# Will this change to a Trainium2 kernel pass its check?

The kernel runs 3 model parts in a row (switch, bloom560, glmedge) on the 8 cores of one Trainium2 chip. It is written with Tile and Bass and kept as a source tree under src/, which a build step joins into one file. The check builds it, runs it in the instruction-level simulator with the race detector on, and compares the outputs with a reference. The source before the change passes.

## The change

~~~diff
--- a/src/bloom560/mlp.py
+++ b/src/bloom560/mlp.py
@@ -2,6 +2,7 @@
 from src.bloom560.outproj import HALVES
 from src.common.columns import turned
 from src.common.kernel import ACTF
+from src.common.order import finished
 BANKS = ((None, 2, 7, 3), (4, 5, 6, 3))
 def up(k, side, ready=None):
     nc, a, pe, act, s = k.nc, k.a, k.pe, k.act, k.nc.scalar
@@ -49,11 +50,13 @@
     return done
 def round_partial(k, half, tick):
     k.pe.wait(k.nc.vector, tick)
-    return k.dve(k.nc.vector.tensor_copy((k.a.pp_0, k.a.pp_1)[half][:], k.a.bank((2, 7)[half])))
+    k.dve(k.nc.vector.tensor_copy((k.a.pp_0, k.a.pp_1)[half][:], k.a.bank((2, 7)[half])), by=2)
+    finished(k, k.dve, f"pp_{half}", before=1)
 def round_own(k, half, tick):
     lo, hi = HALVES[half]
     k.pe.wait(k.nc.vector, tick)
-    return k.dve(k.nc.vector.tensor_copy((k.a.y1b_0, k.a.y1b_1)[half][:], k.a.ps[:, lo:hi]))
+    k.dve(k.nc.vector.tensor_copy((k.a.y1b_0, k.a.y1b_1)[half][:], k.a.ps[:, lo:hi]), by=2)
+    finished(k, k.dve, f"y1b_{half}", before=1)
 def add_partial(k, half):
     lo, hi = HALVES[half]
     return k.pe(k.nc.tensor.matmul(k.a.ps[:, lo:hi], k.a.ident[:], (k.a.pr_0, k.a.pr_1)[half][:], start=False, stop=True, skip_group_check=True))
--- a/src/bloom560/sections.py
+++ b/src/bloom560/sections.py
@@ -42,7 +42,9 @@
         load.load_up(k, (3,))
         load.load_row_biases(k)
         load.load_down(k, range(4))
+        glm_load.load_gate(k, range(EARLIER))
         attention.attention(k)
+EARLIER = 3
 def project(k):
     nc = k.nc
     with section(
@@ -53,12 +55,10 @@
     ):
         touch(k, pe="wo2 wu2_0 wu2_1 wu2_2 wu2_3 wd2_0 wd2_1", act="hid2", dve="z3 h3t x3r")
         rest(k, "mix2")
-        glm_load.load_gate_up(k)
+        glm_load.load_gate(k, range(EARLIER, 8))
         outproj.begin(k)
         warm(k, 2, 4)
         ticks = outproj.project(k)
-        k.pe.wait(nc.sync, ticks[-1])
-        glm_load.load_down(k)
         ready = outproj.norm(k, ticks)
         finished(k, k.act, "h3t")
         finished(k, k.dve, "h3t")
@@ -66,6 +66,9 @@
             biased = outproj.row_bias(k, 1, lo)
         kept = glm_front.keep_rows(k, k.pe(biased))
         gelu = mlp.up(k, 0, ready)
+        k.act.wait(nc.sync, gelu[0])
+        glm_load.load_up(k)
+        glm_load.load_down(k)
         k.dve.wait(nc.tensor, kept)
         mlp.down(k, 0, 0, range(EARLY), gelu)
 EARLY = 6
@@ -73,9 +76,9 @@
     nc, v = k.nc, k.nc.vector
     with section(
         k, "bloom_neighbour",
-        pe="ps h3p hid2 hr2 wu2_0 wu2_1 wu2_2 wu2_3 wd2_0 wd2_1 wd2_2 wd2_3 part2 sum3",
+        pe="ps h3p hid2 hr2 wu2_0 wu2_1 wu2_2 wu2_3 wd2_0 wd2_1 wd2_2 wd2_3",
         act="colv w3u",
-        dve="ps colv w3g part2 x3r hid2",
+        dve="ps colv w3g",
     ):
         gate, up = glm_mlp.Fold(k, k.a.w3g), glm_mlp.Fold(k, k.a.w3u)
         gate.multiply(on_dve=True)
@@ -88,8 +91,8 @@
         finished(k, k.dve, "pq3")
         up.multiply(range(2))
         glm_front.add_kept(k, sums)
+        finished(k, k.dve, "part2", "x3r", "hid2", "hr2")
         mlp.round_partial(k, 0, mlp.down(k, 1, 0, range(4, FT), stop=True))
-        finished(k, k.dve, "pp_0")
         mlp.down(k, 1, 1, range(8), start=True)
 def rows(k):
     with section(
@@ -103,7 +106,7 @@
         finished(k, k.dve, "z4")
         up.multiply(range(2, 8))
         mlp.round_partial(k, 1, mlp.down(k, 1, 1, range(8, FT), stop=True))
-        finished(k, k.dve, "pp_1", "ps")
+        finished(k, k.dve, "ps")
         up.add(range(2), done=2)
         mlp.down(k, 0, 0, range(EARLY, FT))
 def feed(k):
@@ -114,7 +117,7 @@
     ):
         rest(k, "z4")
         mlp.round_own(k, 0, mlp.add_partial(k, 0))
-        finished(k, k.dve, "y1b_0", "ps")
+        finished(k, k.dve, "ps")
         glm_mlp.Fold(k, k.a.w3u).add(range(2, 8), done=8)
         mlp.down(k, 0, 1, range(10))
 
--- a/src/common/order.py
+++ b/src/common/order.py
@@ -13,8 +13,8 @@
             self.seen[engine] = tick
     def reset(self):
         self.n, self.seen = 0, {}
-def finished(k, counter, *names):
-    k.early.setdefault((counter.sem, counter.n), []).extend(getattr(k.a, x)[:] for x in names)
+def finished(k, counter, *names, before=0):
+    k.early.setdefault((counter.sem, counter.n - before), []).extend(getattr(k.a, x)[:] for x in names)
 @contextmanager
 def section(k, name, **uses):
     counters = dict(pe=k.pe, act=k.act, dve=k.dve, pool=k.pool)
--- a/src/common/warm.py
+++ b/src/common/warm.py
@@ -8,7 +8,7 @@
     for name in pe.split():
         nc.tensor.matmul(k.a.bank(bank)[0:1, 0:1], column(name), k.a.zeros[:, 0:1], start=True, stop=True)
     for names, eng, c, row in ((act, nc.scalar, k.act, 0), (dve, nc.vector, k.dve, 32)):
-        cells = [column(name) for name in names.split()] + [k.a.bank(spare)[row : row + 1, 0:1]]
+        cells = [column(name) for name in names.split()] + ([] if spare is None else [k.a.bank(spare)[row : row + 1, 0:1]])
         for cell in cells:
             rows = slice(0, 128) if cell.shape[0] == 128 else slice(row, row + 1)
             last = eng.activation(cell, k.a.zeros[rows, 0:1], ACTF.Copy) if eng is nc.scalar else eng.memset(cell, 0.0)
--- a/src/glmedge/front.py
+++ b/src/glmedge/front.py
@@ -1,5 +1,7 @@
 from src.common.kernel import ACTF, ALU
 from src.common.norm import mean_square
+from src.common.order import finished
+from src.common.warm import touch
 from src.bloom560.outproj import HALVES
 from src.glmedge.config import EPS, R
 def constants(k):
@@ -29,6 +31,7 @@
     for half, (c, tick) in enumerate(copied):
         c.wait(nc.tensor, tick)
         ticks.append(pe(nc.tensor.matmul(a.bank((6, 3)[half])[0:64, :], a.sum3[:], a.part2[:, 512 * half : 512 * half + 512], start=True, stop=True)))
+    finished(k, pe, "part2", "sum3")
     for half, (eng, c, copy) in enumerate(engines[::-1]):
         pe.wait(eng, ticks[half])
         c(copy(a.pq3[32:64, 512 * half : 512 * half + 512], a.bank((6, 3)[half])[32:64, :]))
@@ -40,6 +43,7 @@
         k.dve(v.tensor_tensor(a.x3r[0:32, lo:hi], a.bank((6, 3)[half])[0:32, :], a.x3r[0:32, lo:hi], op=ALU.add))
 def normalize(k):
     nc, a, v, s, dve, act = k.nc, k.a, k.nc.vector, k.nc.scalar, k.dve, k.act
+    touch(k, act="gate3 r3", dve="y1r z4", spare=None)
     for i, (lo, hi) in enumerate(HALVES):
         dve.wait(s, dve(v.tensor_tensor(a.y1r[0:32, lo:hi], a.x3r[0:32, lo:hi], a.prq3[0:32, lo:hi], op=ALU.add)))
         squared = act(mean_square(nc, s, a.gate3[0:32, 0:512], a.y1r[0:32, lo:hi], R, a.r3[0:32, i : i + 1]))
--- a/src/glmedge/load.py
+++ b/src/glmedge/load.py
@@ -1,10 +1,12 @@
-def load_gate_up(k):
-    st, a = k.stream, k.a
-    for name, tile in (("gate", a.w3g), ("up", a.w3u)):
-        w = k.ins[f"glmedge_w_{name}"][:, :].rearrange("(h p k) f -> h p k f", h=2, p=128)
-        for h in range(2):
-            for k0 in range(0, 8, 2):
-                st.load(tile, tile[:, h, k0 : k0 + 2, :], w[h, :, k0 : k0 + 2, :])
+def load_pieces(k, name, tile, pieces):
+    w = k.ins[f"glmedge_w_{name}"][:, :].rearrange("(h p k) f -> h p k f", h=2, p=128)
+    for i in pieces:
+        h, rows = i // 4, slice(2 * (i % 4), 2 * (i % 4) + 2)
+        k.stream.load(tile, tile[:, h, rows, :], w[h, :, rows, :])
+def load_gate(k, pieces):
+    load_pieces(k, "gate", k.a.w3g, pieces)
+def load_up(k):
+    load_pieces(k, "up", k.a.w3u, range(8))
 def load_down(k):
     w = k.ins["glmedge_w_down"][:, :].rearrange("(p k) f -> p k f", p=128)
     for i in range(6):
--- a/src/glmedge/mlp.py
+++ b/src/glmedge/mlp.py
@@ -59,8 +59,8 @@
             last = nc.tensor.matmul(out, a.hid3[:, m, :], a.wd3[:, m, cols], start=m == 0, stop=m == FT - 1)
         eng, c, copy = (nc.scalar, k.act, nc.scalar.copy) if n % 2 else (nc.vector, k.dve, nc.vector.tensor_copy)
         pe.wait(eng, pe(last))
-        c(copy(getattr(a, f"part3_{n}")[:], out))
-        finished(k, c, f"part3_{n}")
+        c(copy(getattr(a, f"part3_{n}")[:], out), by=2)
+        finished(k, c, f"part3_{n}", before=1)
 def rows(n):
     return slice(32 * (n // 2), 32 * (n // 2) + 16)
 def pieces(k):
@@ -75,6 +75,6 @@
     tick = k.pe(nc.tensor.matmul(total(k, n), a.same16[:], getattr(a, f"parts3_{n}")[:], start=False, stop=True))
     eng, c, copy = (nc.scalar, k.act, nc.scalar.copy) if n % 2 else (nc.vector, k.dve, nc.vector.tensor_copy)
     k.pe.wait(eng, tick)
-    c(copy(getattr(a, f"y2_{n}")[rows(n), :], total(k, n)))
-    finished(k, c, f"y2_{n}")
+    c(copy(getattr(a, f"y2_{n}")[rows(n), :], total(k, n)), by=2)
+    finished(k, c, f"y2_{n}", before=1)
 
--- a/src/glmedge/sections.py
+++ b/src/glmedge/sections.py
@@ -14,7 +14,6 @@
         bloom_mlp.down(k, 0, 1, range(10, FT))
         bloom_mlp.round_own(k, 1, bloom_mlp.add_partial(k, 1))
         finished(k, k.pe, "hid2", "pr_1", "wd2_2", "wd2_3")
-        finished(k, k.dve, "y1b_1")
         mlp.down(k, mlp.gate_up(k, turned))
 def finish(k):
     with section(k, "glm_sum", pe="ps same16 parts3_0 parts3_1 parts3_2 parts3_3 parts3_4 pick3 y1b_0 y1b_1", act="ps", dve="ps"):
--- a/src/schedule.py
+++ b/src/schedule.py
@@ -32,8 +32,8 @@
             to.swap([(a.prq3[0:32, :], a.pq3[32:64, :])])
             to.swap([(a.pr_0[:], a.pp_0[:])])
             bloom.rows(k)
+            to.gather(a.x4n[:], a.z4[1:32:2, :], repeat="R j f -> S (R j) f")
             to.swap([(a.pr_1[:], a.pp_1[:])])
-            to.gather(a.x4n[:], a.z4[1:32:2, :], repeat="R j f -> S (R j) f")
             bloom.feed(k)
             to.move(y1.moves(0))
         on_rank0(k, y0.store)
~~~

## Review

The diff adds a before parameter to finished in src/common/order.py and passes by=2 to counters. Question: how do the counter, finished and section in src/common/order.py turn a tick into a wait or a release?

~~~text
$ cat -n src/common/order.py | sed -n '1,70p'
1	from contextlib import contextmanager
2	class Counter:
3	    def __init__(self, tc, name, engine):
4	        self.sem, self.engine, self.n = tc.alloc_semaphore(name), engine, 0
5	        self.seen = {}
6	    def __call__(self, ins, by=1):
7	        ins.then_inc(self.sem, by)
8	        self.n += by
9	        return self.n
10	    def wait(self, engine, tick):
11	        if tick > self.seen.get(engine, 0):
12	            engine.wait_ge(self.sem, tick)
13	            self.seen[engine] = tick
14	    def reset(self):
15	        self.n, self.seen = 0, {}
16	def finished(k, counter, *names):
17	    k.early.setdefault((counter.sem, counter.n), []).extend(getattr(k.a, x)[:] for x in names)
18	@contextmanager
19	def section(k, name, **uses):
20	    counters = dict(pe=k.pe, act=k.act, dve=k.dve, pool=k.pool)
21	    for c in counters.values():
22	        c.reset()
23	    k.stream.reset()
24	    k.early, done = {}, {}
25	    with k.tc.tile_critical(name=name, done=done):
26	        yield
27	        for which, names in uses.items():
28	            c = counters[which]
29	            assert c.n, (name, which)
30	            done.setdefault((c.sem, c.n), []).extend(getattr(k.a, x)[:] for x in names.split())
31	        for key, tensors in (*k.early.items(), *k.stream.done.items()):
32	            done.setdefault(key, []).extend(tensors)
~~~

src/common/order.py lines 16-32 show that finished stores names under the pair of semaphore and count, and section merges these with stream.done at its end, resetting every counter at its start. The diff splits the weight loads and calls k.stream.load in src/glmedge/load.py. Question: how does the stream count loads, and under which semaphore values are the loaded tiles released?

~~~text
$ cat -n src/common/stream.py | sed -n '1,60p'
1	RING = 12
2	class Stream:
3	    def __init__(self, tc):
4	        self.queue = tc.nc.sync
5	        self.ring = [tc.alloc_semaphore(f"load{i}") for i in range(RING)]
6	        self.next, self.counts, self.done = 0, [0] * RING, {}
7	    def reset(self):
8	        self.counts, self.done = [0] * RING, {}
9	    def load(self, tensor, out, in_):
10	        i = self.next
11	        self.next = (i + 1) % RING
12	        sem = self.ring[i]
13	        if self.counts[i]:
14	            self.queue.wait_ge(sem, self.counts[i])
15	        self.queue.dma_start(out=out, in_=in_).then_inc(sem, 16)
16	        self.counts[i] += 16
17	        self.done.setdefault((sem, self.counts[i]), []).append(tensor[:])
18	        return sem, self.counts[i]
19	def bunch(k, loads):
20	    for _, out, in_ in loads:
21	        k.nc.scalar.dma_start(out=out, in_=in_).then_inc(k.bunch, 16)
22	    ticket = k.bunch, 16 * len(loads)
23	    k.stream.done.setdefault(ticket, []).extend(tensor[:] for tensor, _, _ in loads)
24	    return ticket
25	def landed(engine, *tickets):
26	    for sem, count in tickets:
27	        engine.wait_ge(sem, count)
28	def rest(k, name):
29	    k.stream.load(getattr(k.a, name), k.a.first_column(name)[64:65, :], k.ins["bloom560_b_o"][0:1].unsqueeze(0))
~~~

src/common/stream.py lines 1-18 show a ring of 12 semaphores, each load whose semaphore already has a count waiting on that count before issue, and the done list keyed by semaphore and count. The diff moves three gate loads to bloom_attention and the up and down loads within bloom_outproj. Question: which tiles do the sections of src/bloom560/sections.py use, declare and release, and what is ahead of each load?

~~~text
$ cat -n src/bloom560/sections.py | sed -n '1,80p'
1	from src.bloom560 import attention, front, load, mlp, outproj, prepare
2	from src.bloom560.config import FT
3	from src.common.kernel import ACTF
4	from src.common.norm import LN_EXP
5	from src.common.order import finished, section
6	from src.common.stream import rest
7	from src.common.warm import touch, warm
8	from src.glmedge import front as glm_front
9	from src.glmedge import load as glm_load
10	from src.glmedge import mlp as glm_mlp
11	from src.switch import combine
12	def begin(k):
13	    with section(
14	        k, "bloom_norm",
15	        pe="ps comb back_in ident z2 zeros vrows vquads wraw2 ba2 wext2 bx2",
16	        act="ps zeros y0b mv2 z2t",
17	        dve="ps y0b st2 mv2 z2 cols bias2",
18	    ):
19	        touch(k, pe="comb", act="z2t", dve="y0b z2")
20	        k.act.wait(k.nc.scalar, k.act(k.nc.scalar.activation(k.a.y0b[:, 767:768], k.a.zeros[:, 0:1], ACTF.Copy)))
21	        rest(k, "back")
22	        load.load_up(k, (2,))
23	        warm(k, 4, 4)
24	        ticks = combine.combine(k)
25	        summed = prepare.bias_sums(k)
26	        front.norm(k, *ticks)
27	        finished(k, k.dve, "z2t")
28	        prepare.biases(k, summed)
29	def attend(k):
30	    with section(
31	        k, "bloom_attention",
32	        pe="ps ident wqkv2 zall2_0 zall2_1 zall2_2 zall2_3 vt2 qa2 qb2 k2 p2 pt2 v2 nat2 zeros",
33	        act="ps zeros bias2 qa2 vt2 v2 s2 negm2 p2 pt2 mix2",
34	        dve="ps bias2 qa2 qb2 k2 v2 alibi2 negm2 s2 pt2 rec2 nat2 mix2",
35	        pool="pick3 sum3",
36	    ):
37	        glm_front.constants(k)
38	        touch(k, pe="wqkv2", act="qa2 vt2 v2 p2", dve="k2 qb2 s2 mix2")
39	        prepare.pad(k)
40	        warm(k, 3, 4)
41	        rest(k, "z2t")
42	        load.load_up(k, (3,))
43	        load.load_row_biases(k)
44	        load.load_down(k, range(4))
45	        attention.attention(k)
46	def project(k):
47	    nc = k.nc
48	    with section(
49	        k, "bloom_outproj",
50	        pe="ps zeros ones brow2 ident y0b got2 wo2 z3 hid2 wu2_0 wu2_1 wu2_2 wu2_3 wd2_0 wd2_1",
51	        act="ps zeros mv2 shift2 z3 colv hid2 cols",
52	        dve="ps st2 mv2 shift2 z3 colv x3r",
53	    ):
54	        touch(k, pe="wo2 wu2_0 wu2_1 wu2_2 wu2_3 wd2_0 wd2_1", act="hid2", dve="z3 h3t x3r")
55	        rest(k, "mix2")
56	        glm_load.load_gate_up(k)
57	        outproj.begin(k)
58	        warm(k, 2, 4)
59	        ticks = outproj.project(k)
60	        k.pe.wait(nc.sync, ticks[-1])
61	        glm_load.load_down(k)
62	        ready = outproj.norm(k, ticks)
63	        finished(k, k.act, "h3t")
64	        finished(k, k.dve, "h3t")
65	        for lo, _ in outproj.HALVES:
66	            biased = outproj.row_bias(k, 1, lo)
67	        kept = glm_front.keep_rows(k, k.pe(biased))
68	        gelu = mlp.up(k, 0, ready)
69	        k.dve.wait(nc.tensor, kept)
70	        mlp.down(k, 0, 0, range(EARLY), gelu)
71	EARLY = 6
72	def neighbour(k):
73	    nc, v = k.nc, k.nc.vector
74	    with section(
75	        k, "bloom_neighbour",
76	        pe="ps h3p hid2 hr2 wu2_0 wu2_1 wu2_2 wu2_3 wd2_0 wd2_1 wd2_2 wd2_3 part2 sum3",
77	        act="colv w3u",
78	        dve="ps colv w3g part2 x3r hid2",
79	    ):
80	        gate, up = glm_mlp.Fold(k, k.a.w3g), glm_mlp.Fold(k, k.a.w3u)
~~~

The diff also exchanges the order of a gather and a swap in src/schedule.py. Question: in which order does src/schedule.py run sections, swaps, gathers and moves?

~~~text
$ cat -n src/schedule.py | sed -n '1,70p'
1	from concourse import mybir
2	from src.bloom560 import sections as bloom
3	from src.common.exchange import Blocks, Rows, exchange, on_rank0, relay
4	from src.glmedge import mlp as glm_mlp
5	from src.glmedge import sections as glm
6	from src.switch import sections as switch
7	from src.switch.fallback import fallback, read_flag
8	HEADS, ROWS = "R p S t -> S p R t", "R (S j) a f -> S (R j) a f"
9	def run(k):
10	    a = k.a
11	    y0, y1 = Rows(k, [a.y0b], k.outs[0]), Rows(k, [a.y1b_0, a.y1b_1], k.outs[1])
12	    y2 = Blocks(k, glm_mlp.pieces(k), a.y2all, k.outs[2])
13	    with k.tc.manual_schedule():
14	        switch.attend(k)
15	        exchange(k, [(a.got1a[0:64], a.mix1a[0:64]), (a.got1b[64:128], a.mix1b[64:128])], rearrange=HEADS)
16	        switch.dispatch(k)
17	        exchange(k, [(a.sent_in[:], a.sent[:])], rearrange=ROWS, sizes=dict(j=16))
18	        switch.expert(k)
19	        exchange(k, [(a.back_in[:], a.back[:])], rearrange=ROWS, sizes=dict(j=16))
20	        fallback(k, read_flag(k))
21	        bloom.begin(k)
22	        quarters = enumerate((a.zall2_0, a.zall2_1, a.zall2_2, a.zall2_3))
23	        exchange(k, [(out[:].rearrange("p r k t -> p r (k t)"), a.z2t[:, b, :, :].rearrange("p k t -> p (k t)")) for b, out in quarters], repeat="R p f -> S p R f")
24	        bloom.attend(k)
25	        y0.own()
26	        exchange(k, [(a.got2[:], a.mix2[:])], rearrange=HEADS)
27	        bloom.project(k)
28	        outs = [a.h3p[:], a.prq3[0:32, :], a.pr_0[:], a.x4n[:], a.pr_1[:], *(every for _, every, _ in y0.moves() + y1.moves(0))]
29	        with relay(k, outs) as to:
30	            to.swap([(a.h3p[:], a.h3t[:])], y0.moves())
31	            bloom.neighbour(k)
32	            to.swap([(a.prq3[0:32, :], a.pq3[32:64, :])])
33	            to.swap([(a.pr_0[:], a.pp_0[:])])
34	            bloom.rows(k)
35	            to.swap([(a.pr_1[:], a.pp_1[:])])
36	            to.gather(a.x4n[:], a.z4[1:32:2, :], repeat="R j f -> S (R j) f")
37	            bloom.feed(k)
38	            to.move(y1.moves(0))
39	        on_rank0(k, y0.store)
40	        on_rank0(k, lambda: y1.store(0))
41	        glm.feed(k)
42	        on_rank0(k, y1.own)
43	        parts = [(getattr(a, f"parts3_{n}")[:], getattr(a, f"part3_{n}")[:]) for n in range(len(glm_mlp.PIECES))]
44	        last = lambda: (glm.finish(k), y2.own())
45	        exchange(k, parts, y1.moves(1), lambda: y1.store(1), last, y2.moves(), rearrange="R (S j) f -> S (R j) f", sizes=dict(j=16))
46	        on_rank0(k, y2.store, mybir.EngineType.Activation)
~~~

src/bloom560/sections.py lines 42-45 show where the first three gate pieces now go, in bloom_attention, and lines 56-61 the old places. The files do not show where w3g, w3u and wd3 lie. Question: where are w3g, w3u, wd3, y1r, gate3 and wqkv2 placed in memory?

~~~text
$ grep -rnE 'w3g|w3u|\bwd3\b|\bgate3\b|wqkv2|\by1r\b' src
src/bloom560/sections.py:32:        pe="ps ident wqkv2 zall2_0 zall2_1 zall2_2 zall2_3 vt2 qa2 qb2 k2 p2 pt2 v2 nat2 zeros",
src/bloom560/sections.py:38:        touch(k, pe="wqkv2", act="qa2 vt2 v2 p2", dve="k2 qb2 s2 mix2")
src/bloom560/sections.py:77:        act="colv w3u",
src/bloom560/sections.py:78:        dve="ps colv w3g part2 x3r hid2",
src/bloom560/sections.py:80:        gate, up = glm_mlp.Fold(k, k.a.w3g), glm_mlp.Fold(k, k.a.w3u)
src/bloom560/sections.py:98:        act="colv w3u r3 gate3 y1r",
src/bloom560/sections.py:99:        dve="colv w3u x3r prq3 y1r r3",
src/bloom560/sections.py:101:        up = glm_mlp.Fold(k, k.a.w3u)
src/bloom560/sections.py:113:        dve="w3u colv",
src/bloom560/sections.py:118:        glm_mlp.Fold(k, k.a.w3u).add(range(2, 8), done=8)
src/bloom560/plan.py:6:    **stack(WQ2, ("wraw2", [3, 6, 128], BF), ("wqkv2", [6, 3, 128], BF), end=A0),
src/bloom560/prepare.py:31:            out = a.wqkv2[0:43, t - 1, :, :]
src/bloom560/prepare.py:34:            scaled = act(s.activation(a.wqkv2[:, t, :, :], a.wraw2[:, :, t, :], ACTF.Copy, scale=columns.six(a, "bloom560_g_a", t)))
src/bloom560/qkv.py:15:            last = nc.tensor.matmul(out, a.wqkv2[:, t, m, :], self.z[b][:, :, t, :], start=t == 0, stop=t == KIN - 1)
src/switch/sections.py:118:        act="ps zeros colv hc relu1 eo back wraw2 wqkv2",
src/switch/sections.py:119:        dve="ps colv cnt ncmax flag hc relu1 hid1 eo back alibi2 wqkv2 wext2",
src/glmedge/sections.py:8:        pe="ps w3g w3u x4n x4 hid3 wd3 ident",
src/glmedge/sections.py:9:        act="ps gate3 x4",
src/glmedge/sections.py:10:        dve="ps gate3 hid3",
src/glmedge/mlp.py:37:    for i, w in enumerate((a.w3g, a.w3u)):
src/glmedge/mlp.py:48:                gate = act(s.activation(a.gate3[:, lo:hi], a.bank(3 + first // 4)[:, 0 : hi - lo], ACTF.Silu))
src/glmedge/mlp.py:51:                ticks.append(dve(v.tensor_tensor(hid[:, lo:hi], a.gate3[:, lo:hi], a.bank(5 + first // 4)[:, 0 : hi - lo], op=ALU.mult)))
src/glmedge/mlp.py:59:            last = nc.tensor.matmul(out, a.hid3[:, m, :], a.wd3[:, m, cols], start=m == 0, stop=m == FT - 1)
src/glmedge/front.py:44:        dve.wait(s, dve(v.tensor_tensor(a.y1r[0:32, lo:hi], a.x3r[0:32, lo:hi], a.prq3[0:32, lo:hi], op=ALU.add)))
src/glmedge/front.py:45:        squared = act(mean_square(nc, s, a.gate3[0:32, 0:512], a.y1r[0:32, lo:hi], R, a.r3[0:32, i : i + 1]))
src/glmedge/front.py:53:    return dve(v.tensor_scalar_mul(a.z4[0:32, :], a.y1r[0:32, :], a.r3[0:32, 0:1]))
src/glmedge/plan.py:4:    **stack(W0 + 16_384, ("w3g", [2, 8, 768], BF), ("w3u", [2, 8, 768], BF), end=WU2),
src/glmedge/plan.py:5:    **stack(WO2, ("wd3", [6, 2048], BF), end=A0),
src/glmedge/plan.py:9:    **stack(A0 + 10_752, ("y1r", [1024], BF)),
src/glmedge/plan.py:11:    **stack(A0 + 30_208, ("hid3", [6, 128], BF), ("gate3", [768], F32), ("x4", [8, 128], BF), ("junk3", [512], BF), end=A0 + 38_400),
src/glmedge/load.py:3:    for name, tile in (("gate", a.w3g), ("up", a.w3u)):
src/glmedge/load.py:11:        k.stream.load(k.a.wd3, k.a.wd3[:, i, :], w[:, i, :])
~~~

src/schedule.py lines 28-38 show the relay and the order of swaps, and src/bloom560/sections.py lines 74-80 the start of bloom_neighbour. The diff drops part2 and sum3 from its pe list and part2, x3r and hid2 from its dve list; hid2 stays under pe. Question: which operations in the remaining lines read those tiles and after which counts do the releases stand?

~~~text
$ cat -n src/bloom560/sections.py | sed -n '80,125p'
80	        gate, up = glm_mlp.Fold(k, k.a.w3g), glm_mlp.Fold(k, k.a.w3u)
81	        gate.multiply(on_dve=True)
82	        gate.add()
83	        mlp.pick_rows(k, 0)
84	        gelu = mlp.up(k, 1)
85	        nc.scalar.preload_act_table_set(LN_EXP)
86	        sums = glm_front.sum_rows(k, mlp.rows_down(k, mlp.pick_rows(k, 1, gelu)), lambda: mlp.down(k, 1, 0, range(4), gelu, start=True))
87	        finished(k, k.act, "ps", "hid2", "cols", "part2", "pq3")
88	        finished(k, k.dve, "pq3")
89	        up.multiply(range(2))
90	        glm_front.add_kept(k, sums)
91	        mlp.round_partial(k, 0, mlp.down(k, 1, 0, range(4, FT), stop=True))
92	        finished(k, k.dve, "pp_0")
93	        mlp.down(k, 1, 1, range(8), start=True)
94	def rows(k):
95	    with section(
96	        k, "bloom_rows",
97	        pe="ps hid2 wd2_1 wd2_2 wd2_3",
98	        act="colv w3u r3 gate3 y1r",
99	        dve="colv w3u x3r prq3 y1r r3",
100	    ):
101	        up = glm_mlp.Fold(k, k.a.w3u)
102	        glm_front.normalize(k)
103	        finished(k, k.dve, "z4")
104	        up.multiply(range(2, 8))
105	        mlp.round_partial(k, 1, mlp.down(k, 1, 1, range(8, FT), stop=True))
106	        finished(k, k.dve, "pp_1", "ps")
107	        up.add(range(2), done=2)
108	        mlp.down(k, 0, 0, range(EARLY, FT))
109	def feed(k):
110	    with section(
111	        k, "bloom_mlp",
112	        pe="ps ident hid2 pr_0 wd2_0 wd2_1 wd2_2",
113	        dve="w3u colv",
114	    ):
115	        rest(k, "z4")
116	        mlp.round_own(k, 0, mlp.add_partial(k, 0))
117	        finished(k, k.dve, "y1b_0", "ps")
118	        glm_mlp.Fold(k, k.a.w3u).add(range(2, 8), done=8)
119	        mlp.down(k, 0, 1, range(10))
~~~

src/glmedge/plan.py lines 4-11 give w3g and w3u one stack from W0 plus 16384 ending at WU2, and wd3 from WO2 with end=A0; src/bloom560/plan.py line 6 gives wraw2 and wqkv2 from WQ2 with end=A0. The lines for gate3 and y1r lie there too. Question: what do all the plans define for the bases, and which tiles overlap the new early writes?

~~~text
$ grep -rnE 'stack\(|^[A-Z0-9_, ]+ = .*[0-9]|def stack|tile_critical|\.pool|bank\(self|manual_schedule' src
src/bloom560/config.py:1:D, DIN, F = 1024, 768, 2048
src/bloom560/config.py:2:KT, KIN, FT = D // 128, DIN // 128, F // 128
src/bloom560/config.py:3:EPS = 1e-5
src/bloom560/config.py:4:BIG = 1.0e30
src/bloom560/sections.py:71:EARLY = 6
src/bloom560/mlp.py:5:BANKS = ((None, 2, 7, 3), (4, 5, 6, 3))
src/bloom560/plan.py:5:    **stack(WO2, ("wo2", [8, 1024], BF)),
src/bloom560/plan.py:6:    **stack(WQ2, ("wraw2", [3, 6, 128], BF), ("wqkv2", [6, 3, 128], BF), end=A0),
src/bloom560/plan.py:7:    **stack(WU2 + 16_384, ("wext2", [3, 6, 128], BF), end=WU2 + 21_504),
src/bloom560/plan.py:8:    **stack(W0 + 40_960, ("s2", [2, 1024], F32), ("p2", [2, 1024], BF), ("pt2", [2, 1024], BF), end=W0 + 57_344),
src/bloom560/plan.py:9:    **stack(W0 + 57_344, ("alibi2", [2, 1024], F32), end=WU2),
src/bloom560/plan.py:10:    **stack(
src/bloom560/plan.py:15:    **stack(A0 + 22_016, *((f"zall2_{b}", [8, 6, 32], BF) for b in range(4)), ("mix2", [8, 128], BF), ("got2", [8, 128], BF)),
src/bloom560/plan.py:16:    **stack(A0 + 4608, ("h3p", [8, 128], BF), ("pp_0", [512], BF), ("pp_1", [512], BF), ("pr_0", [512], BF), ("pr_1", [512], BF), end=A0 + 22_016),
src/bloom560/plan.py:17:    **stack(A0 + 22_016, ("hid2", [32, 128], BF), ("h3t", [8, 128], BF), ("z3", [1024], BF)),
src/bloom560/plan.py:18:    **stack(A0 + 38_944, ("y1b_0", [512], BF), ("y1b_1", [512], BF), ("brow2", [2, 1024], BF), end=A0 + 45_088),
src/bloom560/plan.py:19:    **stack(
src/bloom560/outproj.py:6:HALVES = ((0, 512), (512, 1024))
src/bloom560/prepare.py:7:    return k.pool(g.memset(a.wext2[:, :, 4:6, :], 0.0))
src/bloom560/prepare.py:15:    a, g, v, s, pool, dve, act = k.a, k.nc.gpsimd, k.nc.vector, k.nc.scalar, k.pool, k.dve, k.act
src/bloom560/qkv.py:4:Q, K, V, TURNED = range(4)
src/bloom560/qkv.py:13:        out = a.bank(self.banks[m])[:, 256 * b : 256 * b + 256].rearrange("p (r j) -> p r j", r=8)
src/bloom560/qkv.py:20:        cols, bank, head_a, head_b = slice(512 * c, 512 * c + 512), a.bank(self.banks[m]), slice(0, 64), slice(64, 128)
src/bloom560/qkv.py:37:        vt = a.bank(self.banks[TURNED], dtype=BF)[:, 0:512]
src/switch/experts.py:46:    k.pool.wait(nc.tensor, zeros)
src/switch/config.py:1:T, D, F, E = 1024, 768, 1536, 8
src/switch/config.py:2:KT = D // 128
src/switch/config.py:3:FT = F // 128
src/switch/config.py:4:EPS = 1e-6
src/switch/config.py:5:SLOTS = 176
src/switch/config.py:6:WINDOW = 32
src/switch/sections.py:22:        k.pool.wait(nc.tensor, first)
src/switch/sections.py:56:        k.pool.wait(nc.tensor, got_w[qkv.K])
src/switch/sections.py:58:        k.pool.wait(nc.tensor, got_w[qkv.Q])
src/switch/sections.py:69:        ones = k.pool(nc.gpsimd.memset(a.v1[:, :, :, 64:65], 1.0))
src/switch/sections.py:71:        k.pool.wait(nc.gpsimd, k.pool(nc.gpsimd.memset(a.got1a[:], 0.0)))
src/switch/sections.py:72:        k.pool.wait(nc.gpsimd, k.pool(nc.gpsimd.memset(a.wo1[64:128, 4:8, :], 0.0)))
src/switch/sections.py:79:        k.pool.wait(nc.vector, first)
src/switch/sections.py:84:        k.pool.wait(nc.tensor, got_w[qkv.V])
src/switch/sections.py:124:        tail = k.pool(nc.gpsimd.memset(a.hid1[:, :, experts.SLOTS :], 0.0))
(113 lines in all)
~~~

src/glmedge/plan.py line 4 and src/bloom560/plan.py lines 8-9 put w3g below s2, p2 and pt2 at W0 plus 40960, while w3u shares with them. The output was cut before the switch plan and bases. Question: which tiles lie at W0 plus 16384 to 40960?

~~~text
$ grep -rnE 'W0|WU2\b|WO2|WQ2|A0\b|^    +\("?[a-z0-9_]+", \[|^    \*|^        \*' src
src/bloom560/plan.py:1:from src.common.arena import A0, BF, F32, W0, WO2, WQ2, WU2, stack
src/bloom560/plan.py:3:    **{f"wu2_{c}": (WU2 + at, [2, 2048], BF) for c, at in enumerate((0, 8192, 24_576, 32_768))},
src/bloom560/plan.py:4:    **{f"wd2_{c}": (at, [4, 1024], BF) for c, at in enumerate((WU2 + 40_960, WU2 + 49_152, W0, W0 + 8192))},
src/bloom560/plan.py:5:    **stack(WO2, ("wo2", [8, 1024], BF)),
src/bloom560/plan.py:6:    **stack(WQ2, ("wraw2", [3, 6, 128], BF), ("wqkv2", [6, 3, 128], BF), end=A0),
src/bloom560/plan.py:7:    **stack(WU2 + 16_384, ("wext2", [3, 6, 128], BF), end=WU2 + 21_504),
src/bloom560/plan.py:8:    **stack(W0 + 40_960, ("s2", [2, 1024], F32), ("p2", [2, 1024], BF), ("pt2", [2, 1024], BF), end=W0 + 57_344),
src/bloom560/plan.py:9:    **stack(W0 + 57_344, ("alibi2", [2, 1024], F32), end=WU2),
src/bloom560/plan.py:10:    **stack(
src/bloom560/plan.py:11:        A0,
src/bloom560/plan.py:12:        ("y0b", [768], BF), ("z2", [768], BF), ("z2t", [4, 6, 32], BF), ("qa2", [1024], BF), ("qb2", [1024], BF), ("k2", [1024], BF),
src/bloom560/plan.py:13:        ("vt2", [1024], BF), ("v2", [8, 2, 65], BF), ("nat2", [4, 64], BF), end=A0 + 22_016,
src/bloom560/plan.py:15:    **stack(A0 + 22_016, *((f"zall2_{b}", [8, 6, 32], BF) for b in range(4)), ("mix2", [8, 128], BF), ("got2", [8, 128], BF)),
src/bloom560/plan.py:16:    **stack(A0 + 4608, ("h3p", [8, 128], BF), ("pp_0", [512], BF), ("pp_1", [512], BF), ("pr_0", [512], BF), ("pr_1", [512], BF), end=A0 + 22_016),
src/bloom560/plan.py:17:    **stack(A0 + 22_016, ("hid2", [32, 128], BF), ("h3t", [8, 128], BF), ("z3", [1024], BF)),
src/bloom560/plan.py:18:    **stack(A0 + 38_944, ("y1b_0", [512], BF), ("y1b_1", [512], BF), ("brow2", [2, 1024], BF), end=A0 + 45_088),
src/bloom560/plan.py:19:    **stack(
src/bloom560/plan.py:20:        A0 + 47_136,
src/bloom560/plan.py:21:        ("colv", [70], F32), ("ba2", [6], BF), ("bx2", [6], BF), ("negm2", [16], F32), ("rec2", [8], F32), ("bias2", [4], F32), ("st2", [4, 6], F32), ("mv2", [2], F32), ("shift2", [1], F32), end=A0 + 48_160,
src/switch/plan.py:1:from src.common.arena import A0, BF, F32, I32, W0, WU2, stack
src/switch/plan.py:3:E0 = W0
src/switch/plan.py:4:N0 = WU2 + 37_376
src/switch/plan.py:6:    **stack(E0, ("w_e_gate", [6, 1536], BF), ("w_e_up", [6, 1536], BF), ("w_e_down", [12, 768], BF), end=WU2),
src/switch/plan.py:7:    **stack(N0, ("w_raw", [3, 6, 192], BF), ("six", [1032], BF), ("eight", [1024], BF), end=N0 + 11_520),
src/switch/plan.py:8:    **stack(N0 + 11_520, ("wo1", [8, 768], BF), end=WU2 + 65_536),
src/switch/plan.py:9:    **stack(WU2 + 28_672, ("xo", [768], BF)),
src/switch/plan.py:10:    **stack(WU2 + 30_720, ("bias_a", [1920], BF), ("bias_b", [1408], BF), end=N0),
src/switch/plan.py:11:    **stack(A0, ("x1all", [8, 768], BF), ("h1t", [6, 1024], BF)),
src/switch/plan.py:12:    **stack(A0, ("s1", [2, 1024], F32), ("p1", [2, 1024], BF), ("nat1", [4, 64], BF)),
src/switch/plan.py:13:    **stack(WU2 + 24_576, ("pt1", [2, 1024], BF)),
src/switch/plan.py:14:    **stack(A0 + 45_088, ("qf1", [1024], BF), end=A0 + 48_160),
src/switch/plan.py:15:    **stack(A0 + 24_576, ("qa1", [1024], BF), ("k1", [1024], BF), ("v1", [8, 2, 65], BF), ("qb1", [512], BF), ("mix1a", [8, 128], BF), ("got1a", [8, 128], BF)),
src/switch/plan.py:16:    **stack(A0 + 22_016, ("mix1b", [8, 64], BF)),
src/switch/plan.py:17:    **stack(A0 + 42_016, ("got1b", [8, 64], BF)),
src/switch/plan.py:18:    **stack(
src/switch/plan.py:19:        A0 + 35_872,
src/switch/plan.py:20:        ("sel", [2, 128], BF), ("comb", [2, 128], BF), ("compact", [2, 256], BF), ("expand", [2, 2, 128], BF),
src/switch/plan.py:21:        ("sent_in", [2, 768], BF), ("back_in", [2, 768], BF),
src/switch/plan.py:23:    **stack(WU2 + 21_504, ("junk_v", [768], BF), ("junk_s", [768], BF)),
src/switch/plan.py:24:    **stack(
(82 lines in all)
~~~

The plan lines show that the gate tile overlaps w_e_gate, w_e_up and w_e_down of src/switch/plan.py line 6, and that src/bloom560/plan.py line 17 puts h3t and z3 near gate3. The new touch in normalize writes 128 rows. Question: where do z4, r3, prq3, x3r and x4n lie in the glmedge plan?

~~~text
$ cat -n src/glmedge/plan.py | sed -n '1,30p'
1	from src.common.arena import A0, BF, F32, W0, WO2, WU2, stack
2	from src.glmedge.config import PIECES
3	PLAN = {
4	    **stack(W0 + 16_384, ("w3g", [2, 8, 768], BF), ("w3u", [2, 8, 768], BF), end=WU2),
5	    **stack(WO2, ("wd3", [6, 2048], BF), end=A0),
6	    **stack(A0 + 22_016, *((f"{name}_{n}", [p.stop - p.start], BF) for name in ("part3", "parts3") for n, p in enumerate(PIECES))),
7	    **stack(A0 + 1536, ("z4", [1024], BF)),
8	    **stack(A0 + 10_752, ("part2", [1024], BF), ("x3r", [1024], F32), ("pq3", [1024], BF), ("prq3", [1024], BF), ("hr2", [16, 32], BF), end=A0 + 22_016),
9	    **stack(A0 + 10_752, ("y1r", [1024], BF)),
10	    **stack(WU2 + 24_576, ("y2all", [2048], BF), *((f"y2_{n}", [p.stop - p.start], BF) for n, p in enumerate(PIECES))),
11	    **stack(A0 + 30_208, ("hid3", [6, 128], BF), ("gate3", [768], F32), ("x4", [8, 128], BF), ("junk3", [512], BF), end=A0 + 38_400),
12	    **stack(A0 + 45_088, ("x4n", [1024], BF)),
13	    **stack(A0 + 38_400, ("r3", [2], F32), end=A0 + 38_944),
14	    **stack(A0 + 48_160, ("pick3", [16], BF), ("sum3", [64], BF)),
15	}
~~~

The same touch takes names and, with spare None, no bank cell. Question: what does touch in src/common/warm.py write for each name, what does it count, and can it run with an empty pe list or leave a write unordered against the following ones?

~~~text
$ cat -n src/common/warm.py | sed -n '1,40p'
1	from src.common.kernel import ACTF
2	def warm(k, bank, n):
3	    out = k.a.bank(bank) if isinstance(bank, int) else bank
4	    for _ in range(n):
5	        k.nc.tensor.matmul(out, k.a.zeros[:, 0:128], k.a.zeros[:], start=True, stop=True)
6	def touch(k, pe="", act="", dve="", bank=7, spare=6):
7	    nc, column = k.nc, k.a.first_column
8	    for name in pe.split():
9	        nc.tensor.matmul(k.a.bank(bank)[0:1, 0:1], column(name), k.a.zeros[:, 0:1], start=True, stop=True)
10	    for names, eng, c, row in ((act, nc.scalar, k.act, 0), (dve, nc.vector, k.dve, 32)):
11	        cells = [column(name) for name in names.split()] + [k.a.bank(spare)[row : row + 1, 0:1]]
12	        for cell in cells:
13	            rows = slice(0, 128) if cell.shape[0] == 128 else slice(row, row + 1)
14	            last = eng.activation(cell, k.a.zeros[rows, 0:1], ACTF.Copy) if eng is nc.scalar else eng.memset(cell, 0.0)
15	        c.wait(eng, c(last))
16	    return k.dve.n
~~~

The diff changes mlp rounding and the wait gelu[0] that now gates w3u and wd3. Question: in src/bloom560/mlp.py, which engine and count do up, down, round_partial and pick_rows use, and does gelu[0] come after the last read of wo2?

~~~text
$ cat -n src/bloom560/mlp.py | sed -n '1,62p'
1	from src.bloom560.config import FT, KT
2	from src.bloom560.outproj import HALVES
3	from src.common.columns import turned
4	from src.common.kernel import ACTF
5	BANKS = ((None, 2, 7, 3), (4, 5, 6, 3))
6	def up(k, side, ready=None):
7	    nc, a, pe, act, s = k.nc, k.a, k.pe, k.act, k.nc.scalar
8	    x, ticks = (a.h3t, a.h3p)[side], []
9	    for g, number in enumerate(BANKS[side]):
10	        first = number is None
11	        out = [a.bank(3 + m)[:, 0:128] if first else a.bank(number)[:, 128 * m : 128 * m + 128] for m in range(4)]
12	        if (side, g) == (0, 3):
13	            act.wait(nc.tensor, ticks[0])
14	        steps = [(m, t) for m in range(4) for t in range(KT)]
15	        for m, t in sorted(steps, key=lambda step: step[1]) if first else steps:
16	            if first:
17	                ready[t][0].wait(nc.tensor, ready[t][1])
18	            w = getattr(a, f"wu2_{t // 2}")
19	            last = nc.tensor.matmul(out[m], w[:, t % 2, 512 * g + m : 512 * g + 512 : 4], x[:, t, :], start=t == 0, stop=t == KT - 1)
20	        pe.wait(s, pe(last))
21	        for m in range(4):
22	            last = s.activation(a.hid2[:, FT * side + 4 * g + m, :], out[m], ACTF.Gelu_apprx_tanh, bias=turned(a, "bloom560_b_up", 4 * m + g))
23	        ticks.append(act(last))
24	    return ticks
25	def down(k, side, half, tiles, ticks=None, start=False, stop=False):
26	    nc, a, (lo, hi) = k.nc, k.a, HALVES[half]
27	    out = a.bank((2, 7)[half]) if side else a.ps[:, lo:hi]
28	    for m in tiles:
29	        if ticks:
30	            k.act.wait(nc.tensor, ticks[m // 4])
31	        w = getattr(a, f"wd2_{m // 4}")
32	        last = nc.tensor.matmul(out, a.hid2[:, FT * side + m, :], w[:, m % 4, lo:hi], start=start and m == 0, stop=stop and m == FT - 1, skip_group_check=not side)
33	    return k.pe(last)
34	def pick_rows(k, side, ticks=None):
35	    v, a, picked, cols = k.nc.vector, k.a, [], slice(16 * side, 16 * side + 16)
36	    for i, tick in enumerate(ticks or [0]):
37	        n = 4 if ticks else FT
38	        k.act.wait(v, tick)
39	        picked.append(k.dve(v.tensor_copy(a.hr2[:, n * i : n * i + n, cols], a.hid2[:, FT * side + n * i : FT * side + n * i + n, 1:32:2])))
40	    return picked
41	def rows_down(k, picked):
42	    nc, a, done = k.nc, k.a, []
43	    for half, (lo, hi) in enumerate(HALVES):
44	        for m in range(FT):
45	            k.dve.wait(nc.tensor, picked[m // 4])
46	            out, w = a.bank(4 + half)[32 * (m % 4) : 32 * (m % 4) + 32, :], getattr(a, f"wd2_{m // 4}")
47	            last = nc.tensor.matmul(out, a.hr2[:, m, :], w[:, m % 4, lo:hi], start=m < 4, stop=m >= FT - 4)
48	        done.append(k.pe(last))
49	    return done
50	def round_partial(k, half, tick):
51	    k.pe.wait(k.nc.vector, tick)
52	    return k.dve(k.nc.vector.tensor_copy((k.a.pp_0, k.a.pp_1)[half][:], k.a.bank((2, 7)[half])))
53	def round_own(k, half, tick):
54	    lo, hi = HALVES[half]
55	    k.pe.wait(k.nc.vector, tick)
56	    return k.dve(k.nc.vector.tensor_copy((k.a.y1b_0, k.a.y1b_1)[half][:], k.a.ps[:, lo:hi]))
57	def add_partial(k, half):
58	    lo, hi = HALVES[half]
59	    return k.pe(k.nc.tensor.matmul(k.a.ps[:, lo:hi], k.a.ident[:], (k.a.pr_0, k.a.pr_1)[half][:], start=False, stop=True, skip_group_check=True))
~~~

In src/bloom560/mlp.py lines 16-23 gelu[0] follows matmuls that wait on ready. src/common/warm.py line 15 makes touch advance the act and dve counts in normalize. Question: does Fold in src/glmedge/mlp.py rely on absolute counts or on section-local ticks that this shifts, and which engines write w3u and which copies produce part3 and y2?

~~~text
$ cat -n src/glmedge/mlp.py | sed -n '1,80p'
1	from src.common.arena import BF
2	from src.common.columns import eight
3	from src.common.kernel import ACTF, ALU
4	from src.common.order import finished
5	from src.glmedge.config import FT, KT, PIECES
6	BANKS = (2, 7, 3, 4, 5)
7	class Fold:
8	    def __init__(self, k, w):
9	        self.k, self.w, self.ticks = k, w, {}
10	    def multiply(self, tiles=range(KT), on_dve=False):
11	        k, s, v, w = self.k, self.k.nc.scalar, self.k.nc.vector, self.w
12	        for t in tiles:
13	            x, g = w[:, 0, t, :], eight(k.a, "glmedge_g_m", t)
14	            self.ticks[t] = (k.dve, k.dve(v.tensor_scalar_mul(x, x, g))) if on_dve else (k.act, k.act(s.activation(x, x, ACTF.Copy, scale=g)))
15	    def add(self, tiles=range(KT), done=0):
16	        k, v, w = self.k, self.k.nc.vector, self.w
17	        for t in tiles:
18	            if t >= done:
19	                counter, tick = self.ticks[t]
20	                counter.wait(v, tick)
21	            last = v.scalar_tensor_tensor(w[:, 0, t, :], w[:, 1, t, :], eight(k.a, "glmedge_g_m", t, 1), w[:, 0, t, :], op0=ALU.mult, op1=ALU.add)
22	        k.dve(last)
23	def turn(k):
24	    nc, a, act = k.nc, k.a, k.act
25	    ticks = []
26	    for half, bank in enumerate((5, 6)):
27	        out = a.bank(bank, dtype=BF)[:, 0:512]
28	        for t in range(4):
29	            last = nc.tensor.transpose(out[:, 128 * t : 128 * t + 128], a.x4n[:, 4 * half + t :: KT], a.ident[:])
30	        k.pe.wait(nc.scalar, k.pe(last))
31	        ticks.append(act(nc.scalar.copy(a.x4[:, 4 * half : 4 * half + 4, :], out.rearrange("p (k r) -> p k r", k=4))))
32	    return ticks
33	def gate_up(k, turned):
34	    nc, a, pe, v, s, dve, act = k.nc, k.a, k.pe, k.nc.vector, k.nc.scalar, k.dve, k.act
35	    hid = a.hid3[:].rearrange("p m t -> p (m t)")
36	    ticks = []
37	    for i, w in enumerate((a.w3g, a.w3u)):
38	        for first, n in ((0, 4), (4, 2)):
39	            for m in range(first, first + n):
40	                out = a.bank(3 + 2 * i + first // 4)[:, 128 * (m % 4) : 128 * (m % 4) + 128]
41	                for t in range(KT):
42	                    act.wait(nc.tensor, turned[i or t // 4])
43	                    last = nc.tensor.matmul(out, w[:, 0, t, m::FT], a.x4[:, t, :], start=t == 0, stop=t == KT - 1)
44	            tick = pe(last)
45	            pe.wait(v if i else s, tick)
46	            lo, hi = 128 * first, 128 * (first + n)
47	            if i == 0:
48	                gate = act(s.activation(a.gate3[:, lo:hi], a.bank(3 + first // 4)[:, 0 : hi - lo], ACTF.Silu))
49	            else:
50	                act.wait(v, gate)
51	                ticks.append(dve(v.tensor_tensor(hid[:, lo:hi], a.gate3[:, lo:hi], a.bank(5 + first // 4)[:, 0 : hi - lo], op=ALU.mult)))
52	    return ticks
53	def down(k, hid):
54	    nc, a, pe = k.nc, k.a, k.pe
55	    for n, cols in enumerate(PIECES):
56	        out = a.bank(BANKS[n])[:, 0 : cols.stop - cols.start]
57	        for m in range(FT):
58	            k.dve.wait(nc.tensor, hid[m // 4])
59	            last = nc.tensor.matmul(out, a.hid3[:, m, :], a.wd3[:, m, cols], start=m == 0, stop=m == FT - 1)
60	        eng, c, copy = (nc.scalar, k.act, nc.scalar.copy) if n % 2 else (nc.vector, k.dve, nc.vector.tensor_copy)
61	        pe.wait(eng, pe(last))
62	        c(copy(getattr(a, f"part3_{n}")[:], out))
63	        finished(k, c, f"part3_{n}")
64	def rows(n):
65	    return slice(32 * (n // 2), 32 * (n // 2) + 16)
66	def pieces(k):
67	    return [(getattr(k.a, f"y2_{n}")[rows(n), :], cols) for n, cols in enumerate(PIECES)]
68	def total(k, n):
69	    return k.a.bank(n % 2)[rows(n), 0 : PIECES[n].stop - PIECES[n].start]
70	def residual(k, n):
71	    cols, y1b = slice(PIECES[n].start % 1024, (PIECES[n].stop - 1) % 1024 + 1), (k.a.y1b_0, k.a.y1b_1)
72	    k.nc.tensor.matmul(total(k, n), k.a.pick3[0:32, :], y1b[cols.start // 512][0:32, cols.start % 512 : (cols.stop - 1) % 512 + 1], start=True, stop=False)
73	def add_up(k, n):
74	    nc, a = k.nc, k.a
75	    tick = k.pe(nc.tensor.matmul(total(k, n), a.same16[:], getattr(a, f"parts3_{n}")[:], start=False, stop=True))
76	    eng, c, copy = (nc.scalar, k.act, nc.scalar.copy) if n % 2 else (nc.vector, k.dve, nc.vector.tensor_copy)
77	    k.pe.wait(eng, tick)
78	    c(copy(getattr(a, f"y2_{n}")[rows(n), :], total(k, n)))
79	    finished(k, c, f"y2_{n}")
~~~

The last lines answer the question: Fold keeps its ticks in its own dictionary (src/glmedge/mlp.py lines 9-22), and done names a tile index, so touch shifts nothing there. multiply puts w3u on the scalar engine by default, and the part3 and y2 copies alternate between vector and scalar. Still unread: glmedge/front.py, exchange.py, Tile's handling of skipped values. Question: does the changed kernel pass the check?

## Verdict

1. The change loads three w3g pieces in bloom_attention, delays w3u and wd3 behind gelu[0], releases several tiles earlier, adds a touch in normalize and swaps the gather with the pr_1 swap.
2. Memory: w3g starts at W0+16384 and takes 24576 bytes, so it ends at W0+40960, where s2 begins; wd2_3 starts at W0+8192, likely ending at 16384. The older overlaps are expert weights, likely released before; their releases were not read.
3. wd3 covers wo2 at WO2. The old wait was ticks[-1] on PE. gelu[0] follows PE matmuls issued after project on the same engine (mlp.py lines 15-23), so the wo2 reads likely still precede the load.
4. Releases: hid2 and hr2 are used on vector by pick_rows, before the new finished; x3r is written in add_kept, also before. The matmuls on part2 and sum3 precede their new PE release in the diff.
5. by=2 with before=1 names the value n-1, which the same instruction's increment from n-2 to n passes (order.py lines 6-9). No other increment of that counter lies between.
6. touch adds ticks, but Fold stores ticks per tile. y1r fills part2's 2048 bytes from A0+10752; gate3 overlaps h3t and z3 as before. Ordering there likely comes from Tile.
7. Heaviest risk: w3g loaded by two sections, and the relay order. stream.py lines 12-17 record each load with its own value. Tile's treatment and the relay remain open, weighed as likely safe.

Forecast: passes.

## The check

~~~text
tile_stack_switch_bloom560_glmedge.py: 40 modules, 1927 lines
Relative error of output 0 in the simulator: 4.141e-03
Relative error of output 1 in the simulator: 6.897e-03
Relative error of output 2 in the simulator: 7.866e-03
1 passed
~~~

## What the pass rests on

The run printed relative errors for outputs 0 to 2 and passed, so no hazard fired. The new wait of nc.sync on gelu[0] seems to order wd3 after the wo2 reads inside one section. Question: what does lib/concourse/tile.py say of accesses inside one tile_critical, of done, and of the order it adds itself?

~~~text
$ grep -rnE 'tile_critical|critical|done' lib/concourse/tile.py
(library or docs, not printed)
~~~

The wait also depends on what reads wo2 and where the address of wo2 is set. Question: which lines of src/ read or load wo2, and where are WO2, WQ2 and A0 defined?

~~~text
$ grep -rnE '\bwo2\b|WO2.*=|WQ2.*=|A0.*= ' src
src/bloom560/sections.py:52:        pe="ps zeros ones brow2 ident y0b got2 wo2 z3 hid2 wu2_0 wu2_1 wu2_2 wu2_3 wd2_0 wd2_1",
src/bloom560/sections.py:56:        touch(k, pe="wo2 wu2_0 wu2_1 wu2_2 wu2_3 wd2_0 wd2_1", act="hid2", dve="z3 h3t x3r")
src/bloom560/plan.py:5:    **stack(WO2, ("wo2", [8, 1024], BF)),
src/bloom560/plan.py:6:    **stack(WQ2, ("wraw2", [3, 6, 128], BF), ("wqkv2", [6, 3, 128], BF), end=A0),
src/bloom560/outproj.py:20:            last = nc.tensor.matmul(a.ps[:, lo:hi], a.got2[:, r, :], a.wo2[:, r, lo:hi], start=False, stop=r == 7, skip_group_check=True)
src/bloom560/load.py:11:        k.stream.load(k.a.wo2, k.a.wo2[:, 4 * h : 4 * h + 4, :], w[:, 4 * h : 4 * h + 4, :])
src/common/arena.py:6:WU2, WO2, WQ2 = 65_536, 131_072, 147_456
src/common/arena.py:7:A0 = 158_208
src/glmedge/plan.py:5:    **stack(WO2, ("wd3", [6, 2048], BF), end=A0),
~~~

The project function in src/bloom560/outproj.py makes the ticks that the old wait used. Question: in src/bloom560/outproj.py, which matmuls read wo2, and what links those reads to the ready ticks that mlp.up waits for?

~~~text
$ cat -n src/bloom560/outproj.py | sed -n '1,60p'
1	from src.bloom560.config import EPS, KT
2	from src.common.arena import BF
3	from src.common.columns import eight
4	from src.common.kernel import ACTF, ALU
5	from src.common.warm import warm
6	HALVES = ((0, 512), (512, 1024))
7	def row_bias(k, i, lo, start=False):
8	    return k.nc.tensor.matmul(k.a.ps[:, lo : lo + 512], k.a.ones[0:1, :], k.a.brow2[0:1, i, lo : lo + 512], start=start, stop=False, skip_group_check=True)
9	def begin(k):
10	    nc, a = k.nc, k.a
11	    for lo, _ in HALVES:
12	        row_bias(k, 0, lo, start=True)
13	    for lo, hi, at in ((0, 512, 0), (512, 768, 512), (768, 1024, 0)):
14	        nc.tensor.matmul(a.ps[:, lo:hi], a.ident[:], a.y0b[:, at : at + hi - lo], start=False, stop=False, skip_group_check=True)
15	def project(k):
16	    nc, a = k.nc, k.a
17	    ticks = []
18	    for lo, hi in HALVES:
19	        for r in range(8):
20	            last = nc.tensor.matmul(a.ps[:, lo:hi], a.got2[:, r, :], a.wo2[:, r, lo:hi], start=False, stop=r == 7, skip_group_check=True)
21	        ticks.append(k.pe(last))
22	    return ticks
23	def norm(k, ticks):
24	    nc, a, pe, v, s, dve, act = k.nc, k.a, k.pe, k.nc.vector, k.nc.scalar, k.dve, k.act
25	    warm(k, 3, 5)
26	    for i, (lo, hi) in enumerate(HALVES):
27	        pe.wait(v, ticks[i])
28	        last = v.bn_stats(out=a.st2[:, i, :], in_=a.ps[:, lo:hi])
29	    dve.wait(v, dve(last))
30	    dve.wait(s, dve(v.bn_aggr(out=a.mv2[:], in_=a.st2[:, 0:2, :])))
31	    act.wait(s, act(s.activation(a.mv2[:, 1:2], a.mv2[:, 1:2], ACTF.Ln, bias=EPS)))
32	    rstd = act(s.activation(a.mv2[:, 1:2], a.mv2[:, 1:2], ACTF.Exp, scale=-0.5))
33	    act.wait(v, rstd)
34	    shift = dve(v.scalar_tensor_tensor(a.shift2[:], a.mv2[:, 0:1], -1.0, a.mv2[:, 1:2], op0=ALU.mult, op1=ALU.mult))
35	    first = dve(v.tensor_scalar(a.z3[:, 0:512], a.ps[:, 0:512], a.mv2[:, 0:1], a.mv2[:, 1:2], op0=ALU.subtract, op1=ALU.mult))
36	    dve.wait(s, shift)
37	    second = act(s.activation(a.z3[:, 512:1024], a.ps[:, 512:1024], ACTF.Identity, bias=a.shift2[:], scale=a.mv2[:, 1:2]))
38	    dve.wait(nc.tensor, first)
39	    act.wait(nc.tensor, second)
40	    ready = {}
41	    for tiles, bank, eng in (((0, 2, 3, 5, 6), 2, v), ((1, 4, 7), 7, s)):
42	        zt = a.bank(bank, dtype=BF).rearrange("p (i t) -> p i t", t=128)
43	        for i, t in enumerate(tiles):
44	            last = nc.tensor.transpose(zt[:, i, :], a.z3[:, t::KT], a.ident[:])
45	        pe.wait(eng, pe(last))
46	        for i, t in enumerate(tiles):
47	            out, g, b = a.h3t[:, t, :], eight(a, "bloom560_g_m", t), eight(a, "bloom560_b_m", t)
48	            if eng is s:
49	                ready[t] = act, act(s.activation(out, zt[:, i, :], ACTF.Identity, bias=b, scale=g))
50	            else:
51	                ready[t] = dve, dve(v.tensor_scalar(out, zt[:, i, :], g, b, op0=ALU.mult, op1=ALU.add))
52	    return ready
~~~

The lines show wo2 read at src/bloom560/outproj.py line 20 and by the touch at src/bloom560/sections.py line 54 (56 after the change), and wd3 placed at the same WO2 of 131072, so the new wait matters. The grep in lib/concourse/tile.py did not show what Tile orders inside a section. Question: without the wait of nc.sync on gelu[0], does the check report wd3 against wo2?

The wait of nc.sync on gelu[0] in src/bloom560/sections.py stands before the w3u and wd3 loads. wd3 starts at WO2, where wo2 lies, and the wo2 matmuls at src/bloom560/outproj.py line 20 precede gelu[0] through norm and mlp.up. The ring waits of src/common/stream.py lines 13-14 count only earlier DMAs. Without the wait, nothing read orders the wd3 DMA after those matmuls within the section, so the race detector should likely report a write of wd3 against a read of wo2.

~~~diff
--- a/src/bloom560/sections.py
+++ b/src/bloom560/sections.py
@@ -66,7 +66,6 @@
             biased = outproj.row_bias(k, 1, lo)
         kept = glm_front.keep_rows(k, k.pe(biased))
         gelu = mlp.up(k, 0, ready)
-        k.act.wait(nc.sync, gelu[0])
         glm_load.load_up(k)
         glm_load.load_down(k)
         k.dve.wait(nc.tensor, kept)
~~~

The build likely succeeds and the simulator stops with a RaceCondition between the wd3 DMA on the sync queue and the wo2 matmul of PE in bloom_outproj, a data race.

~~~text
tile_stack_switch_bloom560_glmedge.py: 40 modules, 1926 lines
E   concourse.bass_interp.WorkerRaceCondition: Worker process crashed during simulation: 1 (exit code 1), 2 (exit code 1), 8 (exit code 1)
E   Worker 1 raised bass_rust.RaceCondition: Single-core race (core 0)
E   WRITE(timed_kernel/wd3_232) without proper synchronization with prior op READ(timed_kernel/wo2_187) which is PE instruction #1026, but this WRITE is only synchronized with PE instructions through #1020. The current op is SDMA packets on HWDGE queue of SP (qSPDynamicHW) engines 0,1,2,3,4,5,6,7,8,9,10,11,12,13,14,15 (#75 on engine 0).
E   Prior Instruction I-2472 :  PE Matmult wait:S[load7]>=64 out=[dt.float32@ps_set+3584:[[4096, 1], [1, 1]]] in=[dt.bfloat16@timed_kernel/zeros_104_set:[[512, 128], [1, 1]], dt.bfloat16@timed_kernel/wo2_187_set:[[8192, 128], [1, 1]]] start_tensor_calc=True stop_tensor_calc=True tile_size=(128, 32) tile_position=(0, 0)  layer=timed_kernel
E   Current Instruction I-2731 :  SP DMACopy wait:S[load2]>=96 out=[dt.bfloat16@timed_kernel/wd3_232_set:[[12288, 128], [1, 2048]]] in=[dt.bfloat16@glmedge_w_down_set:[[12288, 128], [1, 2048]]] queue=qSPDynamicHW mode=Copy oob_is_err=True cce_op=AluOpType.bypass single_packet=False ant_dge_precooked=True  update:S[load2]+=16 layer=timed_kernel
E   Prior READ AP: PhysicalAccessPattern(ap=[[8192, 128], [1, 1]], offset=0, dtype=dt.bfloat16, dynamic_ap_info=None, memref='timed_kernel/wo2_187', memsetref='timed_kernel/wo2_187_set', shape_register=None, bass_ap=None)
E   Current WRITE AP: PhysicalAccessPattern(ap=[[12288, 128], [1, 2048]], offset=0, dtype=dt.bfloat16, dynamic_ap_info=None, memref='timed_kernel/wd3_232', memsetref='timed_kernel/wd3_232_set', shape_register=None, bass_ap=None)
E   Shadow view of prior READ:1419
E   Shadow view of current WRITE:1442
E   Prior Instruction Traceback:
E     File "test_sim_stack_switch_bloom560_glmedge.py", line 1161, in test_tile_stack_switch_bloom560_glmedge
E       _rtest()
E     File "test_sim_stack_switch_bloom560_glmedge.py", line 867, in test_tile_stack_switch_bloom560_glmedge
E       _ret = tile_stack_switch_bloom560_glmedge_kernel(tc, ins, outs)
E     File "src/main.py:32, in tile_stack_switch_bloom560_glmedge_kernel
E       schedule__run(k)
E     File "src/schedule.py:27, in schedule__run
E       bloom560_sections__project(k)
E     File "src/bloom560/sections.py:56, in bloom560_sections__project
E       common_warm__touch(k, pe="wo2 wu2_0 wu2_1 wu2_2 wu2_3 wd2_0 wd2_1", act="hid2", dve="z3 h3t x3r")
E     File "src/common/warm.py:9, in common_warm__touch
E       nc.tensor.matmul(k.a.bank(bank)[0:1, 0:1], column(name), k.a.zeros[:, 0:1], start=True, stop=True)
E   Current Instruction Traceback:
E     File "test_sim_stack_switch_bloom560_glmedge.py", line 1161, in test_tile_stack_switch_bloom560_glmedge
E       _rtest()
E     File "test_sim_stack_switch_bloom560_glmedge.py", line 867, in test_tile_stack_switch_bloom560_glmedge
E       _ret = tile_stack_switch_bloom560_glmedge_kernel(tc, ins, outs)
E     File "src/main.py:32, in tile_stack_switch_bloom560_glmedge_kernel
E       schedule__run(k)
E     File "src/schedule.py:27, in schedule__run
E       bloom560_sections__project(k)
E     File "src/bloom560/sections.py:70, in bloom560_sections__project
E       glmedge_load__load_down(k)
E     File "src/glmedge/load.py:13, in glmedge_load__load_down
E       k.stream.load(k.a.wd3, k.a.wd3[:, i, :], w[:, i, :])
E     File "src/common/stream.py:15, in load
E       self.queue.dma_start(out=out, in_=in_).then_inc(sem, 16)
E   caused by RuntimeError: in instruction I-2731: OpDebugInfo(OpDebugInfoData { op_name: None, tensorizer_id: None, filename: Some("tile_stack_switch_bloom560_glmedge.py"), lineno: Some(92), bass_funcname: Some("common_stream__Stream.load"), kernel_name: Some("test_tile_stack_switch_bloom560_glmedge:timed_kernel"), 
E   (The other workers' errors are in this exception's `raised`, and on stderr.)
1 failed
~~~

## Why

In src/bloom560/sections.py the changed kernel lets nc.sync wait on gelu[0] before it loads w3u and wd3. wd3 starts at WO2, where wo2 lies. gelu[0] follows mlp.up's first matmuls, issued on PE after the matmuls that read wo2. With that wait removed, the run ended in a RaceCondition: the wd3 write was synchronized with PE only through #1020, while the reported wo2 read, the touch matmul of src/common/warm.py line 9, was #1026. The runs do not isolate the earlier releases, by=2, the touch in normalize, the early gate loads or the gather's new place.

In these versions the wd3 load held where nc.sync first waited on a tick that follows the wo2 reads, ticks[-1] before and gelu[0] after, and raced without such a wait.

Read before the verdict: src/common/order.py:1-70, src/common/stream.py:1-60, src/bloom560/sections.py:1-80, src/schedule.py:1-70, src/bloom560/sections.py:80-125, src/glmedge/plan.py:1-30, src/common/warm.py:1-40, src/bloom560/mlp.py:1-62, src/glmedge/mlp.py:1-80.
